# Will this change to a Trainium2 kernel pass its check?

The kernel runs 3 model parts in a row (lintf, moonenc, read2) on the 8 cores of one Trainium2 chip. It is written with Tile and Bass and kept as a source tree under src/, which a build step joins into one file. The check builds it, runs it in the instruction-level simulator with the race detector on, and compares the outputs with a reference. The source before the change passes.

## The change

~~~diff
--- a/src/moonenc/attend.py
+++ b/src/moonenc/attend.py
@@ -16,7 +16,7 @@
         finish(k, t, done)
         whole(done)
 def tensor(k, t, l):
-    order = ("s0 s1 x t0 s2 v t1 s3 w0 t2 s4 w1 w2 t3 s5 w3 m0 t4 w4 w5 m1 t5 w6 w7 m2 m3 w8 f0 m4 f1 m5 f2").split()
+    order = ("s0 s1 x t0 s2 v w0 t1 s3 w1 w2 t2 s4 m0 w3 t3 s5 w4 w5 m1 t4 m2 w6 t5 m3 w7 w8 f0 m4 m5 f1 f2").split()
     steps = {"s": scores.multiply, "t": scores.flip, "w": weigh.multiply, "m": weigh.values, "f": weigh.flip}
     for step in order:
         if step == "v":
@@ -27,23 +27,23 @@
         else:
             steps[step[0]](k, t, int(step[1:]))
 def vector(k, t):
-    for i in range(7):
-        if i < 6:
-            scores.maximum(k, t, i)
-        if i:
-            scores.keep(k, t, i - 1)
+    for i in range(6):
+        scores.maximum(k, t, i)
     for g in range(3):
         weigh.divide(k, t, g)
 def scalar(k, t, l):
     if l == 0:
         k.nc.scalar.preload_act_table(Act.Exp)
-    weigh.keep_values(k, t)
-    for n in range(weigh.COUNT):
+    for n, rows in enumerate(((0,), (1,), (), (2,), (3,), (), (4,), (5,), ())):
+        for i in rows:
+            scores.keep(k, t, i)
+        if n == 0:
+            weigh.keep_values(k, t)
         weigh.exp(k, t, n)
     for g in range(3):
         weigh.keep(k, t, g)
 def finish(k, t, done):
-    counts(done, (k.e0, 1), (k.e1, 2), (k.score_d, 6), (k.low, 6), (k.flip_d, 6), (k.exp, weigh.COUNT))
+    counts(done, (k.e0, 2), (k.e1, 2), (k.score_d, 6), (k.low, 6), (k.flip_d, 6), (k.exp, weigh.COUNT))
     done[(k.score, 6)] = [t.got]
     done[(k.mm, weigh.COUNT)] = [t.kB, t.qB, t.vB]
     done[(k.pv, 3)] = [t.pT, t.V]
--- a/src/moonenc/enter.py
+++ b/src/moonenc/enter.py
@@ -52,7 +52,6 @@
 def run(k, t, l, rows, beside=None):
     done, c, b = {}, k.const, k.banks
     with k.tc.tile_critical(name=f"moon_enter{l}", done=done):
-        touch(k.nc.vector, t.h, t.hT, t.turn, t.hd_k, t.out)
         touch(k.nc.scalar, t.hT, t.hd_k, t.out)
         touch(k.nc.gpsimd, k.norm.root)
         norm.run(k, t, rows[:, :WIDTH], "moonenc_g_a", l, 0, 0, 0, 12, beside)
@@ -73,10 +72,10 @@
         keep(k, t, 1)
         norms.finish(k, done, 1, t.h, rows)
         counts(done, (k.flip_a, 2), (k.low, 2), (k.exp, 2))
-        done[(k.mm, 2)] = [t.hT, weight(t, "w_k", l), weight(t, "w_q", l)]
-        done[(k.val, 2)] = [weight(t, "w_v", l), c.late_f]
+        done[(k.mm, 2)] = [weight(t, "w_k", l), weight(t, "w_q", l)]
+        done[(k.val, 2)] = [weight(t, "w_v", l)]
         done[(k.top, 2)] = [t.tab, t.turn]
-        done[(k.flip, 4)] = [t.hd_k, t.hd_q, c.ident]
+        done[(k.flip, 4)] = [t.hd_k, t.hd_q, t.hT, c.late_f, c.ident]
         done[(k.val_a, 2)] = [t.out, b[3], b[5], b[7]]
         done[(k.flip_d, 2)] = [t.out, *b]
         if beside:
--- a/src/moonenc/plan.py
+++ b/src/moonenc/plan.py
@@ -12,7 +12,7 @@
         ]
     return k.arena.place_all("moon", rows + [
         ("pT", "live", 0, (128, 4608), BF),
-        ("turn", "live", 0, (96, 4, 8, 16, 2), F32),
+        ("turn", "flip", 46400, (96, 4, 8, 16, 2), F32),
         ("out", "live", 4096, (52, 8, 3, 96), BF),
         ("vB", "live", 4608, (52, 768), BF),
         ("gT", "live", 0, (128, 13, 96), BF),
@@ -22,8 +22,8 @@
         ("V", "flip", 54304, (128, 6, 53), BF),
         ("mix", "live", 9216, (128, 6, 52), BF),
         ("mixT", "live", 9856, (52, 8, 96), BF),
-        ("hd_k", "live", 9216, (96, 8, 52), BF),
-        ("hd_q", "live", 10048, (96, 8, 52), BF),
+        ("hd_k", "mail", 832, (96, 8, 52), BF),
+        ("hd_q", "mail", 1664, (96, 8, 52), BF),
         ("mixA", "live", 11392, (52, 8, 96), BF),
         ("h", "live", 12928, (96, 416), BF),
         ("hT", "live", 24896, (128, 4, 96), BF),
--- a/src/moonenc/scores.py
+++ b/src/moonenc/scores.py
@@ -3,15 +3,16 @@
 from src.moonenc.config import HALF, HEAD, MAX_ROW
 ROWS = PSUM["moon.rows"]
 def order_queries(k, t):
-    k.nc.vector.tensor_copy(t.qB[:HEAD].rearrange("p (r t) -> p r t", r=8), t.got[:HEAD, :, 1, :]).then_inc(k.e0, 1)
+    for owners in (slice(0, 2), slice(2, 8)):
+        k.nc.vector.tensor_copy(t.qB[:HEAD].rearrange("p (r t) -> p r t", r=8)[:, owners], t.got[:HEAD, owners, 1, :]).then_inc(k.e0, 1)
 def order(k, t):
     for dst, n in ((t.kB, 0), (t.vB, 2)):
         k.nc.gpsimd.tensor_copy(dst[:HEAD].rearrange("p (r t) -> p r t", r=8), t.got[:HEAD, :, n, :]).then_inc(k.e1, 1)
 def multiply(k, t, i):
-    k.nc.tensor.wait_ge(k.e0, 1)
+    k.nc.tensor.wait_ge(k.e0, min(i, 1) + 1)
     if i >= 2:
         k.nc.tensor.wait_ge(k.score_d, i - 1)
-    warm.inline(k, 2 * (i % 2), 1)
+        warm.inline(k, 2 * (i % 2), 1)
     for c in range(2):
         out = k.banks[2 * (i % 2) + c][:, 128 * (1 - c):128 * (1 - c) + HALF].rearrange("p (r t) -> p r t", r=4)
         put = k.nc.tensor.matmul(out, t.qB[:, 128 * i:128 * i + 128], t.got[:, 4 * c:4 * c + 4, 0, :], start=True, stop=True)
@@ -25,6 +26,6 @@
     k.nc.tensor.transpose(k.half(ROWS)[MAX_ROW:MAX_ROW + 1, 128 * i:128 * i + 128], t.nm[:, i:i + 1], k.const.ident[:]).then_inc(k.low, 1)
 def keep(k, t, i):
     row, tile = slice(MAX_ROW, MAX_ROW + 1), slice(128 * i, 128 * i + 128)
-    k.nc.vector.wait_ge(k.low, i + 1)
-    flips.copy_out(k.nc.vector, t.qB[row, tile], k.half(ROWS)[row, tile]).then_inc(k.flip_d, 1)
+    k.nc.scalar.wait_ge(k.low, i + 1)
+    flips.copy_out(k.nc.scalar, t.qB[row, tile], k.half(ROWS)[row, tile]).then_inc(k.flip_d, 1)
 
~~~

## Review

The diff moves the tiles turn, hd_k and hd_q in src/moonenc/plan.py to new regions and offsets, so shared bytes are the first concern. Which tiles does the whole plan place in the regions flip, mail and live, and at which offsets and sizes?

~~~text
$ cat -n src/moonenc/plan.py | sed -n '1,70p'
1	from src.common.core import BF, F32
2	from src.moonenc.config import KP
3	def place(k):
4	    rows = [(f"w_{n}{l}", "moon", 3328 * j, (KP, 4, 416), BF) for j, n in enumerate("qkv") for l in range(2)]
5	    rows += [(f"w_o{l}", "moon", 9984, (52, 8, 416), BF) for l in range(2)]
6	    for l in range(2):
7	        at = 16640 + 24960 * l
8	        rows += [
9	            (f"w_up{l}", "moon", at, (KP + 1, 4, 1664), BF),
10	            (f"w_dn{l}", "moon", at + 13312, (128, 13, 416), BF),
11	            (f"b_dn{l}", "moon", at + 24128, (1, 416), BF),
12	        ]
13	    return k.arena.place_all("moon", rows + [
14	        ("pT", "live", 0, (128, 4608), BF),
15	        ("turn", "live", 0, (96, 4, 8, 16, 2), F32),
16	        ("out", "live", 4096, (52, 8, 3, 96), BF),
17	        ("vB", "live", 4608, (52, 768), BF),
18	        ("gT", "live", 0, (128, 13, 96), BF),
19	        ("got", "live", 17952, (128, 8, 3, 96), BF),
20	        ("kB", "flip", 51200, (128, 768), BF),
21	        ("qB", "flip", 52736, (128, 768), BF),
22	        ("V", "flip", 54304, (128, 6, 53), BF),
23	        ("mix", "live", 9216, (128, 6, 52), BF),
24	        ("mixT", "live", 9856, (52, 8, 96), BF),
25	        ("hd_k", "live", 9216, (96, 8, 52), BF),
26	        ("hd_q", "live", 10048, (96, 8, 52), BF),
27	        ("mixA", "live", 11392, (52, 8, 96), BF),
28	        ("h", "live", 12928, (96, 416), BF),
29	        ("hT", "live", 24896, (128, 4, 96), BF),
30	        ("x", "live", 22848, (96, 416), F32),
31	        ("nm", "live", 24512, (128, 6), BF),
32	        ("inv", "live", 24544, (128, 6), F32),
33	        ("tab", "live", 24576, (96, 2, 16, 2), F32),
34	        ("raw", "live", 22848, (128, 6, 2, 16), BF),
35	        ("y1", "live", 12928, (96, 416), BF),
36	    ])
37	def weight(t, name, l):
38	    return getattr(t, f"{name}{l}")
39	def qkvo_loads(t, ins, l):
40	    out = []
41	    for n in "kqv":
42	        w = weight(t, f"w_{n}", l)
43	        out.append((w, w[:], ins[f"moonenc_w_{n}"][l].rearrange("(p k) n -> p k n", p=KP)))
44	    w = weight(t, "w_o", l)
45	    return out + [(w, w[:], ins["moonenc_w_o"][l].rearrange("(h e) n -> e h n", h=8))]
46	def mlp_loads(t, ins, l):
47	    up, dn, bd = (weight(t, n, l) for n in ("w_up", "w_dn", "b_dn"))
48	    src, parts = ins["moonenc_w_up"][l].rearrange("(p k) n -> p k n", p=KP), [slice(416 * c, 416 * c + 416) for c in range(4)]
49	    return [
50	        *((up, up[:KP, :, cols], src[:, :, cols]) for cols in parts),
51	        (up, up[KP:, 3, :], ins["moonenc_b_up"][l].rearrange("(o n) -> o n", o=1)),
52	    ], [
53	        (dn, dn[:], ins["moonenc_w_down"][l].rearrange("(k p) n -> p k n", p=128)),
54	        (bd, bd[:], ins["moonenc_b_down"][l].rearrange("(o n) -> o n", o=1)),
55	    ]
56	def angle_loads(t, ins):
57	    return [(t.raw, t.raw[:, :, j, :], ins[n].rearrange("(i p) n -> p i n", p=128)) for j, n in enumerate(("moonenc_cos", "moonenc_sin"))]
~~~

Lines 14 to 35 of src/moonenc/plan.py show kB, qB and V in flip from 51200 on, nothing else in flip, and no tile in mail. From the new offsets of turn, hd_k and hd_q: which other lines of src place tiles in flip or mail, and how large are these regions?

~~~text
$ grep -rnE '["'"'"'](flip|mail)["'"'"']' src
src/common/arena.py:6:    "mail": (6400, 3392),
src/common/arena.py:9:    "flip": (131648, 55296),
src/common/core.py:7:    "flip", "flip_a", "flip_d",
src/common/own.py:5:    return k.arena.place("own", "flip", 45056, (128, TILES * (OWN + PART)), BF)
src/moonenc/plan.py:20:        ("kB", "flip", 51200, (128, 768), BF),
src/moonenc/plan.py:21:        ("qB", "flip", 52736, (128, 768), BF),
src/moonenc/plan.py:22:        ("V", "flip", 54304, (128, 6, 53), BF),
src/read2/plan.py:6:        *((f"wide{q}", "flip", 9216 * q, (128, 4, 1024), BF) for q in range(PAIRS)),
src/read2/plan.py:7:        *((f"last{q}", "flip", 9216 * q + 8192, (128, 512), BF) for q in range(PAIRS)),
src/read2/plan.py:11:        ("o", "mail", 0, (128, 576), BF),
src/read2/plan.py:12:        ("st", "mail", 1152, (128, 2), F32),
src/read2/plan.py:20:        ("xT", "mail", 1664, (128, 5, 16), BF),
src/read2/plan.py:21:        ("xA", "mail", 1856, (128, 8, 5, 16), BF),
src/read2/plan.py:25:        ("yT", "mail", 0, (128, 8, 5, 16), BF),
src/read2/plan.py:27:        ("zT", "mail", 1664, (128, 5, 16), BF),
src/read2/plan.py:28:        ("hA", "mail", 1856, (128, 8, 5, 16), BF),
src/lintf/plan.py:19:        ("w_o", "flip", 0, (128, 8, 1024), BF),
src/lintf/plan.py:20:        ("w_up", "flip", 24576, (128, 8, 512), BF),
src/lintf/plan.py:21:        ("b_up", "flip", 54272, (128, 4), F32),
src/lintf/plan.py:22:        ("w_dn", "flip", 16384, (128, 4, 1024), BF),
src/lintf/plan.py:23:        *((f"h2A{c}", "flip", 32768 + 6144 * c, (128, 8, 4, 96), BF) for c in range(2)),
src/lintf/plan.py:24:        ("hidT", "flip", 9216, (128, 4, 6, 128), BF),
src/lintf/plan.py:32:        ("va", "flip", 51200, (128, 6, 2, 65), BF),
src/lintf/plan.py:34:        ("mixT", "mail", 0, (128, 8, 6, 16), BF),
src/lintf/plan.py:35:        ("mixA", "mail", 1856, (128, 8, 96), BF),
src/lintf/plan.py:37:        *((f"h2T{c}", "mail", 768 * c, (128, 4, 96), BF) for c in range(2)),
src/lintf/plan.py:39:        ("y0_0", "mail", 0, (96, 416), BF), ("y0_1", "moon", 9984, (96, 608), BF),
~~~

The hunk in src/moonenc/enter.py drops a touch and moves hT and late_f among the done entries. In which order are turn, hd_k, hd_q, hT and out touched, written and read there, and on which engines?

~~~text
$ cat -n src/moonenc/enter.py | sed -n '1,80p'
1	from src.common.arena import PSUM
2	from src.common import flips, norms
3	from src.common.core import Alu, counts, touch, whole
4	from src.common.products import product
5	from src.moonenc import norm
6	from src.moonenc.config import HEAD, HEADS, KP, KT, OWN, TURN, WIDTH
7	from src.moonenc.plan import weight
8	BANKS, V_BANKS, FLIP_BANKS = PSUM["moon.k_q"], PSUM["moon.v"], PSUM["moon.heads"]
9	def project(k, t, l, n):
10	    w = weight(t, ("w_k", "w_q")[n], l)
11	    steps = [(t.hT[:KP, kk, :], w[:, kk, :]) for kk in range(KT)]
12	    product(k, k.banks[BANKS[n]][:OWN, :WIDTH], steps).then_inc(k.mm, 1)
13	def values(k, t, l, g):
14	    w = weight(t, "w_v", l)
15	    for j in range(4):
16	        at = HEAD * (4 * g + j)
17	        steps = [(w[:, kk, at:at + HEAD], t.hT[:KP, kk, :]) for kk in range(KT)]
18	        put = product(k, k.banks[V_BANKS[g]][:HEAD, OWN * j:OWN * j + OWN], steps)
19	    put.then_inc(k.val, 1)
20	def keep_values(k, t, g):
21	    k.nc.scalar.wait_ge(k.val, g + 1)
22	    src = k.banks[V_BANKS[g]][:HEAD, :4 * OWN].rearrange("p (h t) -> p h t", h=4)
23	    k.nc.scalar.copy(t.out[:, 4 * g:4 * g + 4, 2, :], src).then_inc(k.val_a, 1)
24	def turn(k, t, n):
25	    nc, z = k.nc, k.banks[BANKS[n]][:OWN, :WIDTH].rearrange("p (h e) -> p h e", h=HEADS)[:, :, :TURN]
26	    hd, shape = (t.hd_k, t.hd_q)[n], [OWN, HEADS, TURN]
27	    by = [t.turn[:, 2 * n + j].rearrange("p h d e -> p h (d e)") for j in range(2)]
28	    nc.vector.wait_ge(k.mm, 1 + n)
29	    for j in range(2):
30	        table = t.tab[:, j:j + 1].rearrange("p o d e -> p o (d e)").to_broadcast(shape)
31	        put = nc.vector.tensor_tensor(by[j], z, table, op=Alu.mult)
32	    put.then_inc(k.low, 1)
33	    nc.vector.drain()
34	    cos, sin = t.turn[:, 2 * n], t.turn[:, 2 * n + 1]
35	    out = hd[:, :, :TURN].rearrange("p h (d e) -> p h d e", e=2)
36	    nc.vector.tensor_tensor(out[:, :, :, 0], cos[:, :, :, 0], sin[:, :, :, 1], op=Alu.subtract)
37	    nc.vector.tensor_tensor(out[:, :, :, 1], cos[:, :, :, 1], sin[:, :, :, 0], op=Alu.add).then_inc(k.top, 1)
38	def rest(k, t, n):
39	    z = k.banks[BANKS[n]][:OWN, :WIDTH].rearrange("p (h e) -> p h e", h=HEADS)
40	    k.nc.scalar.wait_ge(k.low, n + 1)
41	    k.nc.scalar.copy((t.hd_k, t.hd_q)[n][:, :, TURN:], z[:, :, TURN:]).then_inc(k.exp, 1)
42	def flip(k, t, n):
43	    hd = (t.hd_k, t.hd_q)[n]
44	    k.nc.tensor.wait_ge(k.top, n + 1)
45	    k.nc.tensor.wait_ge(k.exp, n + 1)
46	    flips.flip(k, FLIP_BANKS[n], [hd[:, h, :] for h in range(HEADS)], OWN).then_inc(k.flip, 1)
47	def keep(k, t, n):
48	    engine, event = ((k.nc.scalar, k.flip_a), (k.nc.vector, k.flip_d))[n]
49	    engine.wait_ge(k.flip, 3 + n)
50	    src = k.half(FLIP_BANKS[n])[:HEAD, :HEADS * OWN].rearrange("p (h t) -> p h t", h=HEADS)
51	    flips.copy_out(engine, t.out[:, :, n, :], src).then_inc(event, 1)
52	def run(k, t, l, rows, beside=None):
53	    done, c, b = {}, k.const, k.banks
54	    with k.tc.tile_critical(name=f"moon_enter{l}", done=done):
55	        touch(k.nc.vector, t.h, t.hT, t.turn, t.hd_k, t.out)
56	        touch(k.nc.scalar, t.hT, t.hd_k, t.out)
57	        touch(k.nc.gpsimd, k.norm.root)
58	        norm.run(k, t, rows[:, :WIDTH], "moonenc_g_a", l, 0, 0, 0, 12, beside)
59	        norm.ready(k, 0, 0)
60	        project(k, t, l, 0)
61	        project(k, t, l, 1)
62	        values(k, t, l, 0)
63	        turn(k, t, 0)
64	        rest(k, t, 0)
65	        flip(k, t, 0)
66	        values(k, t, l, 1)
67	        turn(k, t, 1)
68	        keep_values(k, t, 0)
69	        keep(k, t, 0)
70	        rest(k, t, 1)
71	        flip(k, t, 1)
72	        keep_values(k, t, 1)
73	        keep(k, t, 1)
74	        norms.finish(k, done, 1, t.h, rows)
75	        counts(done, (k.flip_a, 2), (k.low, 2), (k.exp, 2))
76	        done[(k.mm, 2)] = [t.hT, weight(t, "w_k", l), weight(t, "w_q", l)]
77	        done[(k.val, 2)] = [weight(t, "w_v", l), c.late_f]
78	        done[(k.top, 2)] = [t.tab, t.turn]
79	        done[(k.flip, 4)] = [t.hd_k, t.hd_q, c.ident]
80	        done[(k.val_a, 2)] = [t.out, b[3], b[5], b[7]]
~~~

The other placements in mail are those of lintf and read2, and src/common/own.py line 5 places a tile at flip 45056, below the new turn at 46400. The enter file shows vector using turn, and vector and scalar writing hd_k and hd_q. From the diff's placements: how does src/common/arena.py turn a shared offset into a wait between tiles, and what are the region sizes?

~~~text
$ cat -n src/common/arena.py | sed -n '1,80p'
1	from concourse import mybir
2	BF, F32 = mybir.dt.bfloat16, mybir.dt.float32
3	SIZE = {BF: 2, F32: 4}
4	REGIONS = {
5	    "const": (0, 6400),
6	    "mail": (6400, 3392),
7	    "moon": (9792, 66560),
8	    "table": (76352, 55296),
9	    "flip": (131648, 55296),
10	    "live": (186944, 25888),
11	}
12	TOTAL = 212832
13	BANKS, PAIRED = 8, 4
14	PSUM = {
15	    "lintf.flip": (0, 1),
16	    "lintf.sums": (5, 6, 7, 5),
17	    "lintf.qkv": (2, 3), "lintf.heads": 5,
18	    "lintf.rows": 4,
19	    "lintf.scores": 6, "lintf.state": 7,
20	    "lintf.mix": (0, 1, 0),
21	    "lintf.project": (2, 3), "lintf.norm2": (0, 1),
22	    "lintf.up": (0, 1, 2, 3, 4, 5, 6, 7), "lintf.down": (0, 1, 2, 3),
23	    "lintf.finish": (4, 5), "lintf.rest": (6, 7, 2),
24	    "lintf.beside": (0, 1, 2), "lintf.totals": (0, 1),
25	    "moon.angles": 5, "moon.norm": (7, 5), "moon.k_q": (6, 4), "moon.v": (0, 2), "moon.heads": (1, 3),
26	    "moon.scores": (0, 1),
27	    "moon.rows": 4, "moon.by_token": 7, "moon.weights": (5, 6),
28	    "moon.mix": (7, 0, 2),
29	    "moon.project": (6, 4), "moon.up": (2, 3, 7), "moon.down": (6, 4),
30	    "read.enter": 0, "read.gate": 0, "read.hid": 2, "read.down": (3, 4), "read.sum": 5, "read.roots": 5,
31	    "read.logits": (0, 1, 2, 3), "read.flip": (4, 5), "read.out": (6, 7), "read.merge": (0, 4),
32	    "table": (0, 1, 2, 3),
33	    "idle": 3,
34	}
35	class Arena:
36	    def __init__(self, nc):
37	        self.nc, self.base, self.placed = nc, -(-nc.sbuf_base // 32) * 32, {}
38	        self.slab = nc.sbuf_tensor("slab", [128, TOTAL // 4], F32)
39	        self.slab.__enter__()
40	    def close(self):
41	        self.slab.__exit__(None, None, None)
42	    def place(self, name, region, at, shape, dtype):
43	        first, size = REGIONS[region]
44	        need = SIZE[dtype]
45	        for n in shape[1:]:
46	            need *= n
47	        assert at % 32 == 0 and at + need <= size, f"{name}: {at} + {need} bytes in {region} ({size})"
48	        assert name not in self.placed, name
49	        self.placed[name] = self.nc.alloc_sbuf_tensor_at(name, list(shape), dtype, offset=self.base + first + at)
50	        return self.placed[name]
51	    def place_all(self, prefix, rows):
52	        out = type(prefix, (), {})()
53	        for name, region, at, shape, dtype in rows:
54	            setattr(out, name, self.place(f"{prefix}_{name}", region, at, shape, dtype))
55	        return out
~~~

The region table sets flip at 131648 with 55296 bytes and mail at 6400 with 3392 bytes, and src/common/own.py line 5 holds a flip tile at 45056 sized by TILES, OWN and PART. From that line: what values do these names have, and where are touch, counts and whole defined?

~~~text
$ grep -rnE '\b(TILES|PART|OWN)\b *=|own\.|k\.own|def (touch|counts|whole|flip|copy_out|product|place|inline|ready|finish)\b|\b(attend|enter|leave|lintf|read2|moonenc|mlp)\.(run|place|start)\(|tile_critical|hd_k|t\.y0_0|late_f' src
src/schedule.py:12:    k.const, k.norm, k.own = constants.place(k), norms.place(k), own.place(k)
src/schedule.py:24:    own.prepare(k)
src/common/products.py:1:def product(k, out, steps, first=True, last=True):
src/common/warm.py:1:def inline(k, bank, count, blocks=4):
src/common/arena.py:42:    def place(self, name, region, at, shape, dtype):
src/common/core.py:30:def counts(done, *pairs):
src/common/core.py:33:def whole(done):
src/common/core.py:37:def touch(engine, *tensors):
src/common/stream.py:10:        with k.tc.tile_critical(name=name, done=done):
src/common/constants.py:13:def place(k):
src/common/constants.py:21:        ("late_f", "const", 1312, (128, WIDE), F32),
src/common/constants.py:34:            return k.const.late_f[:, at + first:at + n]
src/common/constants.py:73:    nc.gpsimd.tensor_copy(t.late_f[:], t.late[:])
src/common/own.py:3:TILES, PART, OWN = 6, 16, 96
src/common/own.py:4:def place(k):
src/common/own.py:8:    pool.memset(k.own[:], 0.0)
src/common/own.py:10:    pool.tensor_copy(k.own[:].rearrange("p (i m) -> p i m", i=TILES)[:, :, :PART], mine)
src/common/own.py:12:    return [(k.own[:, OWN * i:OWN * i + OWN], tiles[i][:, cols]) for i in which]
src/common/flips.py:2:def flip(k, bank, blocks, rows):
src/common/flips.py:8:def copy_out(engine, dst, src):
src/common/norms.py:2:def place(k):
src/common/norms.py:41:def finish(k, done, count, *tensors, shifted=False):
src/moonenc/norm.py:28:def ready(k, left_a, left_d):
src/moonenc/tail.py:7:    with k.tc.tile_critical(name=f"moon_tail{l}", done=done):
src/moonenc/tail.py:12:        mlp.run(k, t, l, beside)
src/moonenc/tail.py:16:        done[(k.mm, 7)] = [*(weight(t, n, l) for n in ("w_up", "w_dn", "b_dn")), t.hT, t.gT, c.ident, c.late_f, c.ones, *b[:4], b[5], b[7]]
src/moonenc/layer.py:10:        enter.run(k, t, l, rows, beside)
src/moonenc/layer.py:15:        attend.run(k, t, l, idle)
src/moonenc/layer.py:21:        attend.run(k, t, l, idle)
src/moonenc/layer.py:26:def finish(k, t, l, beside):
src/moonenc/weigh.py:44:def flip(k, t, g):
src/moonenc/plan.py:3:def place(k):
src/moonenc/plan.py:25:        ("hd_k", "live", 9216, (96, 8, 52), BF),
src/moonenc/enter.py:26:    hd, shape = (t.hd_k, t.hd_q)[n], [OWN, HEADS, TURN]
src/moonenc/enter.py:41:    k.nc.scalar.copy((t.hd_k, t.hd_q)[n][:, :, TURN:], z[:, :, TURN:]).then_inc(k.exp, 1)
src/moonenc/enter.py:42:def flip(k, t, n):
src/moonenc/enter.py:43:    hd = (t.hd_k, t.hd_q)[n]
src/moonenc/enter.py:54:    with k.tc.tile_critical(name=f"moon_enter{l}", done=done):
src/moonenc/enter.py:55:        touch(k.nc.vector, t.h, t.hT, t.turn, t.hd_k, t.out)
src/moonenc/enter.py:56:        touch(k.nc.scalar, t.hT, t.hd_k, t.out)
(86 lines in all)
~~~

Arena placement checks the bounds and the name, places the tile at its address and holds no wait of its own, and own holds 672 bfloat16 columns from 45056, 1344 bytes, ending at 46400 where turn begins. From the touch removed in the diff and the done entries: what do touch, counts and whole in src/common/core.py do?

~~~text
$ cat -n src/common/core.py | sed -n '1,60p'
1	from concourse import mybir
2	from src.common import arena
3	BF, F32 = mybir.dt.bfloat16, mybir.dt.float32
4	Act, Alu, AX = mybir.ActivationFunctionType, mybir.AluOpType, mybir.AxisListType
5	EVENTS = (
6	    "stat", "rsq", "shift", "scaled",
7	    "flip", "flip_a", "flip_d",
8	    "mm", "mm_a", "mm_d",
9	    "low", "exp", "top",
10	    "val", "val_a",
11	    "score", "score_a", "score_d",
12	    "pv", "pv_d", "pv_a",
13	    "e0", "e1", "e2", "e3",
14	)
15	class Core:
16	    def __init__(self, tc):
17	        self.tc, self.nc = tc, tc.nc
18	        nc = self.nc
19	        self.arena = arena.Arena(nc)
20	        self.pairs = [nc.alloc_psum_tensor(f"pair{b}", [128, 1024], F32) for b in range(arena.PAIRED // 2)]
21	        single = [nc.alloc_psum_tensor(f"bank{b}", [128, 512], F32) for b in range(arena.PAIRED, arena.BANKS)]
22	        self.banks = [pair[:, 512 * h:512 * h + 512] for pair in self.pairs for h in range(2)] + [one[:] for one in single]
23	        for name in EVENTS:
24	            setattr(self, name, tc.alloc_semaphore(name))
25	        self.pace = tc.alloc_semaphore("pace")
26	    def half(self, b):
27	        return self.banks[b].bitcast(BF)
28	    def close(self):
29	        self.arena.close()
30	def counts(done, *pairs):
31	    for event, count in pairs:
32	        done.setdefault((event, count), [])
33	def whole(done):
34	    for event, tensors in done.items():
35	        handles = {str(one.name): one for one in (getattr(t, "tensor", t) for t in tensors)}
36	        done[event] = [one[:] for one in handles.values()]
37	def touch(engine, *tensors):
38	    engine.clobber_nop([engine.lower_ap(getattr(t, "tensor", t)[:]) for t in tensors])
~~~

The arena's own lines hold no wait, so any order between tiles on shared bytes comes from elsewhere. From tile_critical and its done argument in src/moonenc/enter.py: which files of the docs cover the section and the use of done?

~~~text
$ grep -rnE 'def tile_critical|tile_critical|done: |done\b.*dict|critical' docs
(library or docs, not printed)
~~~

src/common/core.py lines 37 to 38 make touch a nop that declares whole tiles on one engine; counts lists a count without tiles. The grep has hits between lines 118 and 155 of docs/trainium-docs/programming-models/02-tile.md. From the removed touch: what waits does a done section place, per engine or per instruction, and are aliases ordered?

~~~text
$ cat -n docs/trainium-docs/programming-models/02-tile.md | sed -n '116,158p'
(library or docs, not printed)
~~~

The page says that in a section with done= Tile holds a body instruction back until previous work on its tensors is over, and that it takes tensors which alloc_sbuf_tensor_at placed on shared bytes under different names as aliases; a tile listed in done has to be finished at its value. From the new w and exp orders in the diff: what does each step in weigh wait for and increment?

~~~text
$ cat -n src/moonenc/weigh.py | sed -n '1,72p'
1	from src.common.arena import PSUM
2	from src.common import softmax
3	from src.common.products import product
4	from src.moonenc.config import HEAD, SCALE, TILES
5	UNITS, BANKS, V_BANK = PSUM["moon.weights"], PSUM["moon.mix"], PSUM["moon.by_token"]
6	GROUPS = ((0, 1, 2), (3, 4), (5,))
7	COUNT = TILES * TILES // 4
8	def flip_values(k, t):
9	    k.nc.tensor.wait_ge(k.e1, 2)
10	    for j in range(TILES):
11	        put = k.nc.tensor.transpose(k.half(V_BANK)[:, HEAD * j:HEAD * j + HEAD], t.vB[:, 128 * j:128 * j + 128], k.const.ident[:HEAD, :HEAD])
12	    put.then_inc(k.flip, 1)
13	def keep_values(k, t):
14	    k.nc.scalar.wait_ge(k.flip, 1)
15	    src = k.half(V_BANK)[:, :HEAD * TILES].rearrange("p (j e) -> p j e", j=TILES)
16	    k.nc.scalar.copy(t.V[:, :, :HEAD], src).then_inc(k.flip_a, 1)
17	def multiply(k, t, n):
18	    blocks = [divmod(b, TILES) for b in range(4 * n, 4 * n + 4)]
19	    k.nc.tensor.wait_ge(k.e1, 1)
20	    k.nc.tensor.wait_ge(k.flip_d, blocks[-1][0] + 1)
21	    if n >= 2:
22	        k.nc.tensor.wait_ge(k.exp, n - 1)
23	    for m, (i, j) in enumerate(blocks):
24	        put = k.nc.tensor.matmul(k.banks[UNITS[n % 2]][:, 128 * m:128 * m + 128], t.kB[:, 128 * j:128 * j + 128], t.qB[:, 128 * i:128 * i + 128],
25	                                 start=True, stop=True)
26	    put.then_inc(k.mm, 1)
27	def exp(k, t, n):
28	    k.nc.scalar.wait_ge(k.mm, n + 1)
29	    softmax.weights(k, t.pT[:, 512 * n:512 * n + 512], k.banks[UNITS[n % 2]][:], SCALE).then_inc(k.exp, 1)
30	def values(k, t, i):
31	    g = next(g for g, tiles in enumerate(GROUPS) if i in tiles)
32	    k.nc.tensor.wait_ge(k.exp, (TILES * i + TILES - 1) // 4 + 1)
33	    k.nc.tensor.wait_ge(*((k.flip_a, 1), (k.score_d, 5), (k.score_d, 6))[g])
34	    at = 53 * (i - GROUPS[g][0])
35	    steps = [(t.pT[:, 128 * (TILES * i + j):128 * (TILES * i + j) + 128], t.V[:, j, :]) for j in range(TILES)]
36	    put = product(k, k.banks[BANKS[g]][:, at:at + 53], steps)
37	    if i == GROUPS[g][-1]:
38	        put.then_inc(k.pv, 1)
39	def divide(k, t, g):
40	    first, count = GROUPS[g][0], len(GROUPS[g])
41	    ps = k.banks[BANKS[g]][:, :53 * count].rearrange("p (j e) -> p j e", j=count)
42	    k.nc.vector.wait_ge(k.pv, g + 1)
43	    softmax.divided(k, t.mix[:, first:first + count, :], ps[:, :, :HEAD], ps[:, :, HEAD], t.inv[:, first:first + count], [128, count, HEAD]).then_inc(k.pv_d, 1)
44	def flip(k, t, g):
45	    k.nc.tensor.wait_ge(k.pv_d, g + 1)
46	    for n, i in enumerate(GROUPS[g]):
47	        put = k.nc.tensor.transpose(k.half(BANKS[g])[:HEAD, 128 * n:128 * n + 128], t.mix[:, i, :], k.const.ident[:])
48	    put.then_inc(k.flip, 1)
49	def keep(k, t, g):
50	    first, width = 128 * GROUPS[g][0], 128 * len(GROUPS[g])
51	    k.nc.scalar.wait_ge(k.flip, 2 + g)
52	    k.nc.scalar.copy(t.mixT[:].rearrange("p s t -> p (s t)")[:, first:first + width], k.half(BANKS[g])[:HEAD, :width]).then_inc(k.flip_a, 1)
~~~

The weigh lines show the waits: w n needs e1 1, flip_d of its last row tile and, from n = 2 on, an exp count of n-1; m needs an exp count, and flip_a 1 or score_d 5 or 6. The new tensor and scalar orders meet these counts in turn. From the mail aliases of lintf and read2: in what order does src/schedule.py trace lintf, the moon layers and read2?

~~~text
$ cat -n src/schedule.py | sed -n '1,75p'
1	from src.common import constants, core, norms, own, stream
2	from src.lintf import fold
3	from src.lintf import layer as lintf
4	from src.lintf import plan as lintf_plan
5	from src.moonenc import layer as moonenc
6	from src.moonenc import plan as moonenc_plan
7	from src.read2 import layer as read2
8	from src.read2 import plan as read2_plan
9	from src.read2 import table
10	def run(tc, ins, outs):
11	    k = core.Core(tc)
12	    k.const, k.norm, k.own = constants.place(k), norms.place(k), own.place(k)
13	    lt, mt, rt = lintf_plan.place(k), moonenc_plan.place(k), read2_plan.place(k)
14	    with tc.manual_schedule():
15	        program(k, lt, mt, rt, ins, outs)
16	    k.close()
17	def program(k, lt, mt, rt, ins, outs):
18	    weights = stream.Stream(k)
19	    tables = read2_plan.table_loads(rt, ins)
20	    weights.run("load_first", lintf_plan.first_loads(lt, ins), queues=lintf_plan.FIRST_QUEUES)
21	    norms.prepare(k)
22	    constants.prepare(k)
23	    fold.selectors(k, lt)
24	    own.prepare(k)
25	    out, up, down = lintf_plan.later_loads(lt, ins)
26	    weights.run("load_lintf", [out, up, constants.late_loads(k.const, ins), moonenc_plan.angle_loads(mt, ins), moonenc_plan.qkvo_loads(mt, ins, 0)])
27	    lintf.attend_and_share(k, lt)
28	    constants.turn_late(k)
29	    lintf.project_and_share(k, lt)
30	    lintf.fold_up(k, lt)
31	    moonenc.heads(k, mt)
32	    moonenc.tables(k, mt)
33	    (up0, dn0), (up1, dn1) = (moonenc_plan.mlp_loads(mt, ins, l) for l in range(2))
34	    weights.run("load_table0", [tables[:2]], pace=1)
35	    table.run(k, rt, 0)
36	    weights.run("load_down", [down, tables[6:8], tables[10:11]], pace=2)
37	    lintf.expand_and_share(k, lt, 8)
38	    lintf.finish(k, lt, 4, lintf.rest(k, lt, 0, 4, 0, None, "lintf.rest"))
39	    weights.run("load_moon0", [up0], pace=3)
40	    moonenc.enter_and_share(k, mt, 0, lt.y0[0], lintf.rest(k, lt, 0, 0, 4, mt.x))
41	    table.run(k, rt, 3)
42	    weights.run("load_table4", [tables[8:10], dn0], pace=4)
43	    moonenc.attend_and_share(k, mt, 0, 4)
44	    y0 = lintf.keep_rows(k, lt, 0)
45	    table.run(k, rt, 4)
46	    moonenc.finish(k, mt, 0, lintf.rest(k, lt, 4, 4, 0))
47	    weights.run("load_moon1", [moonenc_plan.qkvo_loads(mt, ins, 1), tables[4:6], tables[11:], dn1], pace=5)
48	    moonenc.enter_and_share(k, mt, 1, mt.x, lintf.rest(k, lt, 8, 4, 1))
49	    table.run(k, rt, 2)
50	    moonenc.attend_and_share(k, mt, 1, 4, lambda: lintf.share_rest(k, lt))
51	    weights.run("load_up1", [up1], pace=6)
52	    read2.clear(k, rt)
53	    table.run(k, rt, 5)
54	    weights.run("load_table1", [read2_plan.mlp_loads(rt, ins), tables[2:3]], pace=7)
55	    moonenc.finish(k, mt, 1, read2.fold(k, rt, lintf.totals(k, lt)))
56	    y0 = lintf.keep_rows(k, lt, 1, y0)
57	    read2.enter_and_share(k, rt, mt)
58	    read2.gate_and_share(k, rt, 6)
59	    weights.run("load_table1b", [tables[3:4]], pace=8)
60	    table.run(k, rt, 1, range(4))
61	    read2.sum_and_share(k, rt)
62	    table.run(k, rt, 1, range(4, 8))
63	    halves = [(y0[:, 512 * c:512 * c + 512], outs[0][:, 512 * c:512 * c + 512]) for c in range(2)]
64	    read2.read_and_share(k, rt, halves, (mt.y1[:], outs[1]), 8)
65	    read2.finish(k, rt, outs[2], 12)
~~~

src/schedule.py shows table loads traced around the moon layers: tables[10:11] before enter 0, tables[4:6] before enter 1, and read2.clear only after attend 1. From the grep line that puts wide and last in flip at 9216 q: where do the tables lie, and which mail tiles does read2 share with hd_k and hd_q?

~~~text
$ cat -n src/read2/plan.py | sed -n '1,55p'
1	from src.common.core import BF, F32
2	from src.read2.config import GROUP, GROUPS, PAIRS
3	def place(k):
4	    t = k.arena.place_all("read", [
5	        *((f"tab{q}", "table", 9216 * q, (128, 8, 576), BF) for q in range(PAIRS)),
6	        *((f"wide{q}", "flip", 9216 * q, (128, 4, 1024), BF) for q in range(PAIRS)),
7	        *((f"last{q}", "flip", 9216 * q + 8192, (128, 512), BF) for q in range(PAIRS)),
8	        ("P", "moon", 0, (128, 3, 512), BF),
9	        ("PT", "moon", 3072, (128, 3, 4, 128), BF),
10	        ("acc", "moon", 6144, (128, 576), F32),
11	        ("o", "mail", 0, (128, 576), BF),
12	        ("st", "mail", 1152, (128, 2), F32),
13	        ("diag", "moon", 9600, (128, 8, 128), BF),
14	        ("w_gu", "moon", 16640, (128, 5, 2, 192), BF),
15	        ("w_dn", "moon", 20480, (96, 2, 640), BF),
16	        ("x2", "moon", 23040, (16, 640), BF),
17	        ("sg", "moon", 24320, (128, 192), F32),
18	        ("hid", "moon", 25088, (128, 192), BF),
19	        ("hidT", "moon", 25472, (96, 2, 128), BF),
20	        ("xT", "mail", 1664, (128, 5, 16), BF),
21	        ("xA", "mail", 1856, (128, 8, 5, 16), BF),
22	        ("root", "moon", 27424, (16, 1), F32), ("rK", "moon", 27456, (128, 1), F32),
23	        ("sq", "moon", 28704, (128, 5, 128), BF),
24	        ("xK", "moon", 29984, (128, 5, 128), BF),
25	        ("yT", "mail", 0, (128, 8, 5, 16), BF),
26	        ("yA", "moon", 31264, (128, 8, 5, 16), BF),
27	        ("zT", "mail", 1664, (128, 5, 16), BF),
28	        ("hA", "mail", 1856, (128, 8, 5, 16), BF),
29	        ("hf", "moon", 34304, (128, 6, 128), BF),
30	        ("mx", "moon", 35840, (128, GROUPS), F32),
31	        ("sums", "moon", 35904, (128, GROUPS), F32),
32	        ("neg", "moon", 35968, (128, 4), F32),
33	        ("alpha", "moon", 36000, (128, 4), F32),
34	        ("wt", "moon", 36128, (128, 8), F32),
35	        ("all", "moon", 36160, (128, 8), F32),
36	        ("tiny", "moon", 36192, (128, 4), F32),
37	        ("ms", "moon", 36224, (128, 1), F32),
38	        ("rstd", "moon", 36256, (128, 1), F32),
39	        *((f"oA{g}", "live", (2560, 4864, 17952, 20256)[g], (128, 2, 576), BF) for g in range(4)),
40	        ("stA", "live", 7168, (128, 8, 2), F32),
41	        ("stL", "live", 7232, (128, 8, 2), F32),
42	        ("res0", "moon", 0, (128, 288), BF), ("res1", "moon", 576, (128, 288), BF),
43	    ])
44	    t.oA, t.res = [getattr(t, f"oA{g}") for g in range(4)], [t.res0, t.res1]
45	    for name in ("tab", "wide", "last"):
46	        setattr(t, name, [getattr(t, f"{name}{q}") for q in range(PAIRS)])
47	    return t
48	def mlp_loads(t, ins):
49	    out = []
50	    for j, n in enumerate(("w_gate", "w_up")):
51	        src = ins["read2_" + n]
52	        out.append((t.w_gu, t.w_gu[:, :4, j, :], src[:512].rearrange("(k p) n -> p k n", p=128)))
53	        out.append((t.w_gu, t.w_gu[:64, 4, j, :], src[512:]))
54	    src = ins["read2_w_down"].rearrange("(k p) n -> p k n", p=96)
55	    return out + [(t.w_dn, t.w_dn[:, :, :576], src), (t.w_dn, t.w_dn[:, :, 576:], src[:, :, 512:])]
~~~

read2/plan.py puts wide q at flip 9216 q and last q 8192 above it; PAIRS is not printed, and tables[10:11] enters before enter 0. Pair 5 would span wide5 46080 to 54272, last5 to 55296, over turn at 46400 to 50496. From table_loads, named in src/schedule.py line 19: which tile and bytes does entry 10 write?

~~~text
$ cat -n src/read2/plan.py | sed -n '56,85p'
56	def table_loads(t, ins):
57	    loads, rows = [], GROUP
58	    for n in range(GROUPS):
59	        q, blocks = n // 2, slice(4 * (n % 2), 4 * (n % 2) + 4)
60	        loads.append((t.tab[q], t.tab[q][:, blocks], ins["read2_table"][rows * n:rows * n + rows].rearrange("(b p) n -> p b n", p=128)))
61	    return loads
~~~

Entry 10 writes tab5 in the table region, so no listed table load touches flip; wide5 likely belongs to table.run 5, at line 53 of src/schedule.py, after enter 1. The mail tiles of lintf.rest and Tile's remaining rules stay unread. Does the check agree that the counts and placements hold?

## Verdict

1. The change moves turn, hd_k and hd_q, drops the vector touch in enter, moves hT and late_f to flip 4, splits order_queries and puts keep on scalar.
2. turn: own ends at 45056 + 1344 = 46400; turn ends at 46400 + 4096 = 50496, below kB at 51200. wide5 covers it, but table_loads fills tab, and table.run 5 is traced after attend 1.
3. hd_k and hd_q take mail 832 to 2496; y0_0 ends at 832. The lintf and read2 tiles there were placed under other names, so by the page they are aliases, and for a section with done= Tile orders accesses to aliases outside the body and at its edges. read2.clear follows attend 1. Mail use by lintf.rest inside enter was not read and remains open.
4. Touch: with done=, the page says, Tile holds a body instruction back until previous work on its tensors is over; the dropped touch is likely not needed for that. The later rules of that page were not read.
5. done: the tensor order is project, project, values, flip, values, flip (enter.py 60 to 71), so flip 4 follows the uses of hT there.
6. e0: s0 needs columns 0 to 127, and the first copy gives 2 x 96 = 192; s1 waits for 2.
7. Deadlock weighs most. w0 needs keep 0; w1 and w2 need keep 1 after exp 0; w3 keep 2 after exp 2; w4 keep 3 after exp 3; w6 keep 4 after exp 5; w7 keep 5 after exp 6. Each t precedes its w, and m0 to m5 wait for exp counts of 2, 3, 5, 6, 8, 9. Each wait can be met.
8. m3 waits for score_d 5 and m5 for 6, protecting banks 0 and 2.

Forecast: passes.

## The check

~~~text
tile_stack_lintf_moonenc_read2.py: 48 modules, 2136 lines
Relative error of output 0 in the simulator: 2.978e-03
Relative error of output 1 in the simulator: 3.476e-03
Relative error of output 2 in the simulator: 9.876e-03
1 passed
~~~

## What the pass rests on

The check answers that the changed kernel passes, with errors of at most 9.876e-03, so counts and placements held in this run. One likely support is the place of keep 1 in the scalar stream, since w 1 needs the row that keep 1 writes. Does moving keep 1 behind exp 1 stop the kernel?

In scalar, keep 1 stands before exp 1, so the scalar engine issues the keep that raises flip_d to 2 before it waits for mm 2. weigh.multiply 1 covers blocks 4 to 7, whose last row tile is 1, and waits for flip_d 2; exp 1 waits for mm 2, which weigh.multiply 1 raises. With keep 1 moved behind exp 1, the scalar engine waits for the tensor engine and the tensor engine for the scalar engine. No data changes, so the kernel should deadlock, likely in the run and in attend of layer 0, rather than give wrong values.

~~~diff
--- a/src/moonenc/attend.py
+++ b/src/moonenc/attend.py
@@ -34,7 +34,7 @@
 def scalar(k, t, l):
     if l == 0:
         k.nc.scalar.preload_act_table(Act.Exp)
-    for n, rows in enumerate(((0,), (1,), (), (2,), (3,), (), (4,), (5,), ())):
+    for n, rows in enumerate(((0,), (), (1,), (2,), (3,), (), (4,), (5,), ())):
         for i in rows:
             scores.keep(k, t, i)
         if n == 0:
~~~

Likely a deadlock, in the simulator run and not at the build: the scalar engine should wait for mm at exp 1 and the tensor engine for flip_d at w 1; the vector engine likely waits for pv.

~~~text
tile_stack_lintf_moonenc_read2.py: 48 modules, 2136 lines
E   concourse.bass_interp.DeadlockException: Deadlock detected!
Core 4 deadlocked waiting for Sem106 (flip_a), sem=23 is_ge 26 in I-9792
Core 4 deadlocked waiting for Sem107 (flip_d), sem=12 is_ge 13 in I-1731
Core 4 deadlocked waiting for Sem108 (mm), sem=27 is_ge 28 in I-1895
Core 4 deadlocked waiting for Sem116 (score), sem=10 is_ge 11 in I-1872
Core 4 deadlocked waiting for Sem126 (pace), sem=4 is_ge 5 in I-9814
(cores stuck: [0, 1, 2, 3, 4, 5, 6, 7]; every core's waits and its program are in check.log)
1 failed
~~~

## Why

In src/moonenc/attend.py the scalar stream of the change holds both scores.keep and weigh.exp, and keep 1 stands before exp 1. This keep raises flip_d to 2, for which weigh.multiply 1 waits; exp 1 waits for mm 2, which weigh.multiply 1 raises. With only keep 1 moved behind exp 1, the run deadlocked, and its list names flip_d and mm, each one short. The runs do not isolate the new places of turn, hd_k and hd_q, the dropped touch, the e0 split or the done entries.

In neither passing version did keep 1 stand behind exp 1 in one engine's stream: before the change it was on vector and exp on scalar, after it both were on scalar with keep 1 ahead, and the failing version had it behind.

Read before the verdict: src/moonenc/plan.py:1-70, src/moonenc/enter.py:1-80, src/common/arena.py:1-80, src/common/core.py:1-60, docs/trainium-docs/programming-models/02-tile.md:116-158, src/moonenc/weigh.py:1-72, src/schedule.py:1-75, src/read2/plan.py:1-55, src/read2/plan.py:56-85.
